# Will this change to a Trainium2 kernel pass its check?

The kernel runs 3 model parts in a row (internvit, dcn, santa) on the 8 cores of one Trainium2 chip. It is written with Tile and Bass and kept as a source tree under src/, which a build step joins into one file. The check builds it, runs it in the instruction-level simulator with the race detector on, and compares the outputs with a reference. The source before the change passes.

## The change

~~~diff
--- a/src/common/arena.py
+++ b/src/common/arena.py
@@ -3,6 +3,7 @@
 from src.common.types import BF16, F32, P
 SLOTS, SLOT_BYTES = 15, 8192
 CONST_BYTES = 1536
+LATE_SLOTS, LATE_AT = 4, 8192
 RING_AT = 0
 CONST_AT = RING_AT + SLOTS * SLOT_BYTES
 WORK_AT = CONST_AT + CONST_BYTES
@@ -17,9 +18,10 @@
         assert base + TOTAL <= nc.sbuf_usable_end
         self.base = base
         self.ring = [self._at(f"ring{i}", [SLOT_BYTES // 2], BF16, RING_AT + i * SLOT_BYTES) for i in range(SLOTS)]
+        self.ring += [self._at(f"ring{SLOTS + i}", [SLOT_BYTES // 2], BF16, WORK_AT + LATE_AT + i * SLOT_BYTES) for i in range(LATE_SLOTS)]
         self.pp = [nc.alloc_psum_tensor(f"pp{i}", [P, 2, 512], F32) for i in range(4)]
-    def over_ring(self, name, free, dtype, slot):
-        return self._at(name, free, dtype, RING_AT + slot * SLOT_BYTES)
+    def over_slots(self, layer, places, slot, n=1):
+        return self.place(layer, places, RING_AT + slot * SLOT_BYTES, n * SLOT_BYTES)
     def _at(self, name, free, dtype, offset):
         return self.nc.alloc_sbuf_tensor_at(name, [P, *free], dtype, offset=self.base + offset)
     def place(self, layer, places, area=WORK_AT, limit=WORK_BYTES):
--- a/src/common/stream.py
+++ b/src/common/stream.py
@@ -1,28 +1,28 @@
-from src.common.arena import SLOTS
 class Stream:
     def __init__(self, tc, arena):
         self.arena = arena
-        self.sems = [tc.alloc_semaphore(f"ring_{i}") for i in range(SLOTS)]
-        self.loads, self.index, self.next, self.marks = [], {}, 0, {}
-    def plan(self, loads):
-        for key, parts in loads:
-            self.index[key] = len(self.loads)
-            self.loads.append(parts)
+        self.sems = [tc.alloc_semaphore(f"slot_{i}") for i in range(len(arena.ring))]
+        self.keys, self.loads, self.slots, self.marks = [], {}, {}, {}
+        self.next = 0
+    def plan(self, loads, slots):
+        for (key, parts), slot in zip(loads, slots, strict=True):
+            self.keys.append(key)
+            self.loads[key], self.slots[key] = parts, slot
     def slot(self, key):
-        return self.arena.ring[self.index[key] % SLOTS]
+        return self.arena.ring[self.slots[key]]
     def view(self, key, part=0):
         at = 0
-        for i, (_, (a, b)) in enumerate(self.loads[self.index[key]]):
+        for i, (_, (a, b)) in enumerate(self.loads[key]):
             if i == part:
                 return self.slot(key)[:, at : at + a * b].rearrange("p (a b) -> p a b", a=a)
             at += a * b
     def issue(self, flow, upto, credit=None):
         flow.sp.wait(credit)
-        while self.next <= self.index[upto]:
-            key = next(k for k, i in self.index.items() if i == self.next)
-            sem = self.sems[self.next % SLOTS]
-            for part, (src, _) in enumerate(self.loads[self.next]):
-                self.marks[key] = flow.load(flow.sp, sem, self.view(key, part), src)
+        last = self.keys.index(upto)
+        while self.next <= last:
+            key = self.keys[self.next]
+            for part, (src, _) in enumerate(self.loads[key]):
+                self.marks[key] = flow.load(flow.sp, self.sems[self.slots[key]], self.view(key, part), src)
             flow.finish(self.marks[key], self.slot(key))
             self.next += 1
     def ready(self, lane, key):
--- a/src/dcn/cross1.py
+++ b/src/dcn/cross1.py
@@ -1,15 +1,28 @@
 from src.dcn import config as cfg
 from src.dcn.cross0 import four, product
 from src.common.types import ACT, ALU, BF16, LOG_EXP, P
-def turn_rows(k, f, m, turn):
-    nc = k.nc
-    for i, t in enumerate((m.y0A, m.y0B)):
+def turn_rows(k, f, d, vm, y0a):
+    nc, pp = k.nc, k.arena.pp
+    banks = [pp[3][:, i, :].bitcast(BF16) for i in range(2)]
+    free = [None, None]
+    for b in range(5):
+        bank = banks[b % 2]
+        f.pe.wait(free[b % 2])
         for j in range(8):
-            ins = nc.tensor.transpose(turn[64 * i : 64 * i + 64, j * P : (j + 1) * P], t[:, j, :], k.c.ident[:])
-    t = f.pe.tick(ins)
-    f.act.wait(t)
-    f.finish(f.act.tick(nc.scalar.copy(m.y0r[:], turn)), m.y0r, m.y0A, m.y0B, k.arena.pp[3], k.c.ident)
-def run(k, d, vm):
+            if b < 4:
+                for r in range(2):
+                    ins = nc.tensor.transpose(bank[64 * r : 64 * r + 64, j * P : (j + 1) * P], d.yT[:, 2 * b + r, j, :], k.c.ident[:])
+            else:
+                h, c = j // 4, j % 4 * P
+                ins = nc.tensor.transpose(bank[64 * h : 64 * h + 64, c : c + P], vm.y0B[:, j, :], k.c.ident[:])
+        t = f.pe.tick(ins)
+        lane, copy = (f.dve, nc.vector.tensor_copy) if b % 2 else (f.act, nc.scalar.copy)
+        lane.wait(t)
+        free[b % 2] = lane.tick(copy(y0a[:, b, :], bank)) if b < 4 else lane.tick(copy(vm.y0r[:], bank[:, 0:512]))
+    f.finish(free[0], vm.y0r, y0a, pp[3])
+    f.finish(free[1], y0a, pp[3])
+    f.finish(t, d.yT, vm.y0B, k.c.ident)
+def run(k, d, vm, s):
     nc, pp = k.nc, k.arena.pp
     with k.flows.section("dcn_cross1") as f:
         nc.scalar.preload_act_table_set(LOG_EXP)
@@ -46,8 +59,7 @@
             f.act.wait(tm, sm)
             pm = f.act.tick(nc.scalar.copy(xp[:], turn))
             f.finish(pm, xp, x1, x2)
-        k.stream.issue(f, "sd3", z)
-        turn_rows(k, f, vm, pp[3][:, 0, :].bitcast(BF16))
+        turn_rows(k, f, d, vm, s.y0a)
         f.finish(pm, pp[0], pp[1], pp[2], d.own, d.cols2)
         f.finish(tm, k.c.identf, k.stream.slot("c1"), k.stream.slot("d23"))
 
--- a/src/dcn/plan.py
+++ b/src/dcn/plan.py
@@ -1,10 +1,6 @@
 from src.common.types import BF16, F32
 PLACES = {
     "yT": ([8, 8, 64], BF16, 0),
-    "x1allA": ([8, 2, 256], BF16, 8192),
-    "x1allB": ([8, 2, 256], BF16, 16384),
-    "h1allA": ([8, 2, 256], BF16, 24576),
-    "h1allB": ([8, 2, 256], BF16, 32768),
     "x1hA": ([2, 256], BF16, 49152),
     "own": ([8, 2, 64], BF16, 55296),
     "x1A": ([2, 256], F32, 57344),
@@ -31,11 +27,19 @@
     "h2allA": ([8, 256], BF16, 79872),
     "h2allB": ([8, 256], BF16, 83968),
 }
-LATER = {
+OVER_UP = {
+    "x1allA": ([8, 2, 256], BF16, 0),
+    "x1allB": ([8, 2, 256], BF16, 8192),
+    "h1allA": ([8, 2, 256], BF16, 16384),
+    "h1allB": ([8, 2, 256], BF16, 24576),
+}
+OVER_C0 = {
     "x2A": ([2, 256], F32, 0),
     "x2B": ([2, 256], F32, 2048),
     "xpA": ([2, 256], F32, 4096),
     "xpB": ([2, 256], F32, 6144),
+}
+LATER = {
     "h2A": ([256], BF16, 45056),
     "h2B": ([256], BF16, 45568),
     "y1": ([4, 256], BF16, 47104),
--- a/src/internvit/attend.py
+++ b/src/internvit/attend.py
@@ -22,6 +22,8 @@
         f.dve.wait(m)
         self.free[u] = f.dve.tick(nc.vector.tensor_reduce(v.mneg[:, s % 2, qb, 64:65], buf[:], AX.XY, ALU.max, negate=True))
         self.units += 1
+    def projected(self, f):
+        return (f.pe.sem, f.pe.n, f.pe.section)
     def max_row(self, f, s):
         half, h = STAGES[s]
         v, nc = self.v, self.k.nc
@@ -67,20 +69,18 @@
         a = slice(64 * h, 64 * h + 64)
         f.dve.wait(self.inverse, self.summed[s])
         self.mixfree[s % 2] = f.dve.tick(nc.vector.tensor_mul(out[a, :], self.mixbanks[s % 2][a, :], v.rc[a, s % 2, :]))
-    def stage(self, f, s, ahead, before=None, beside=None):
+    def stage(self, f, s, ahead, before=None):
         for kb in range(cfg.KB):
             self.last = kb
             self.score(f, s, kb)
             if ahead and kb in UNITS_AT:
                 self.max_unit(f, s + 1, UNITS_AT.index(kb))
-            if before is not None and kb in (2, 4):
-                self.invert(f, s - 1, kb // 2 - 1)
-            if before is not None and kb == 5:
+            if before is not None and kb in (1, 3):
+                self.invert(f, s - 1, kb // 2)
+            if before is not None and kb == 4:
                 self.divide(f, s - 1, before)
             if kb == cfg.KB - 1 and ahead:
                 self.max_row(f, s + 1)
-            if beside:
-                beside(kb)
             if kb:
                 self.mix(f, s, kb - 1)
         self.mix(f, s, cfg.KB - 1)
--- a/src/internvit/enter.py
+++ b/src/internvit/enter.py
@@ -40,6 +40,7 @@
         f.pe.wait(*proj.done[0, 0])
         proj.spread(0, 1, pp[1][:, 1, :], proj.heads(0, 1, pp[1][:, 1, :], xb))
         att.max_unit(f, 0, 3)
+        k.stream.issue(f, "sd0", att.projected(f))
         att.max_row(f, 0)
         att.mixfree = [proj.done[1, 1][1], proj.done[0, 1][1]]
         f.pe.wait(*proj.done["v", 1], proj.done[0, 1][0])
--- a/src/internvit/half_b.py
+++ b/src/internvit/half_b.py
@@ -1,5 +1,6 @@
 from src.internvit import config as cfg
 from src.internvit.norm2 import Half
+from src.common.pe import warm
 from src.common.types import BF16, P, wide
 def prepare(k, f, v, m, psum):
     nc = k.nc
@@ -18,23 +19,20 @@
     pp = k.arena.pp
     with k.flows.section("vit_half_b") as f:
         xb = prepare(k, f, v, m, pp[3][:, 1, :].bitcast(BF16).rearrange("p (k q) -> p k q", k=8))
+        att.stage(f, 3, False, v.mixb)
+        att.invert(f, 3, 0)
+        att.invert(f, 3, 1)
         a = Half(k, f, v, m, "A", pp[0][:, 1, 0:128])
-        bank = pp[0][:, 0, :].rearrange("p (k q) -> p k q", k=8)
-        def beside(kb):
-            if kb in (4, 5, 6, 7):
-                a.project(bank, range(2 * kb - 8, 2 * kb - 6))
-        att.stage(f, 3, False, v.mixb, beside)
-        o = a.projected
+        o = a.project(pp[0][:, 0, :].rearrange("p (k q) -> p k q", k=8))
+        att.divide(f, 3, v.mixb)
         f.dve.wait(xb)
         a.residual()
-        att.invert(f, 3, 0)
-        att.invert(f, 3, 1)
         a.mean()
-        att.divide(f, 3, v.mixb)
         f.finish(att.mixfree[1], v.mixb, v.rc, pp[1])
         f.finish(att.exps[att.blocks - 1], pp[2])
         a.center()
         a.variance()
+        warm(k, pp[3][:, 0, :], 60)
         a.finish()
         a.carry()
         f.finish(o, k.stream.slot("wo0"), k.stream.slot("wo1"))
--- a/src/internvit/mlp.py
+++ b/src/internvit/mlp.py
@@ -1,13 +1,14 @@
 from src.internvit import config as cfg
 from src.internvit.feed import Up, down
 from src.internvit.norm2 import Half
+from src.common.pe import warm
 from src.common.types import ALU, GELU, wide
 def first(k, v, m):
     nc, pp = k.nc, k.arena.pp
     with k.flows.section("vit_mlp_a") as f:
         b = Half(k, f, v, m, "B", pp[3][:, 1, 0:128])
         o = b.project(pp[3][:, 0, :].rearrange("p (k q) -> p k q", k=8))
-        k.stream.issue(f, "su2", o)
+        k.stream.issue(f, "sd2", o)
         f.finish(o, v.gotB, k.stream.slot("wo0"), k.stream.slot("wo1"))
         b.residual()
         up = Up(k, f, m, "A")
@@ -38,11 +39,17 @@
             up.part(g)
             up.gelu(g)
         fold(f)
-        f.finish(up.done[3], m.hB, *(k.stream.slot(f"up{j}") for j in range(4)))
+        warm(k, k.arena.pp[2][:, 0, :], 40)
+        f.pool.wait(up.done[3])
+        add(k, f, m, "A")
+        m0 = up.done[3]
+        f.finish(m0, m.hB, *(k.stream.slot(f"up{j}") for j in range(4)))
         f.finish(up.out[3], m.hid, k.late.cols, k.arena.pp[0], k.arena.pp[1])
+        f.end(k.arena.pp[2], k.c.ones, lanes=("pe",))
 def second_down(k, m):
     with k.flows.section("vit_down_b") as f:
         done = down(k, f, m, k.arena.pp[3], None)
+        k.stream.issue(f, "sd3", done)
         share(k, f, m, "B", k.arena.pp[3], done, None)
 def share(k, f, m, h, pair, done, carried):
     nc = k.nc
@@ -56,8 +63,10 @@
     o = f.dve.tick(nc.vector.tensor_add(c[:], c[:], x2[:]))
     f.finish(o, c, x2, pair, k.late.cols)
     f.finish(done, m.hid, *(k.stream.slot(f"down{j}") for j in range(4)))
-def total(k, m, h):
-    with k.flows.section("vit_total" + h) as f:
-        c, g, y = (getattr(m, n + h) for n in ("c", "g", "y0"))
-        f.finish(f.pool.tick(k.nc.gpsimd.tensor_tensor(y[:], c[:], g[:], ALU.add)), c, g, y)
+def add(k, f, m, h):
+    c, g, y = (getattr(m, n + h) for n in ("c", "g", "y0"))
+    f.finish(f.pool.tick(k.nc.gpsimd.tensor_tensor(y[:], c[:], g[:], ALU.add)), c, g, y)
+def total(k, m):
+    with k.flows.section("vit_total_b") as f:
+        add(k, f, m, "B")
 
--- a/src/internvit/plan.py
+++ b/src/internvit/plan.py
@@ -32,13 +32,13 @@
     "mneg": ([2, 4, 72], BF16, 76512),
 }
 MLP = {
-    "hA": ([2, 8, 64], BF16, 8192),
-    "xhA": ([8, 64], BF16, 12288),
-    "xhB": ([8, 64], BF16, 13312),
-    "sqA": ([8, 64], BF16, 14336),
-    "sqB": ([8, 64], BF16, 15360),
-    "rsA": ([64], F32, 16384),
-    "rsB": ([64], F32, 16640),
+    "hA": ([2, 8, 64], BF16, 79872),
+    "xhA": ([8, 64], BF16, 81920),
+    "xhB": ([8, 64], BF16, 82944),
+    "sqA": ([8, 64], BF16, 83968),
+    "sqB": ([8, 64], BF16, 84992),
+    "rsA": ([64], F32, 86016),
+    "rsB": ([64], F32, 86272),
     "x2A": ([8, 64], F32, 40960),
     "cA": ([8, 64], F32, 43008),
     "x2B": ([8, 64], F32, 45056),
@@ -48,7 +48,7 @@
     "hid": ([16, 128], BF16, 51200),
     "y0A": ([8, 64], BF16, 59392),
     "y0B": ([8, 64], BF16, 60416),
-    "y0r": ([1024], BF16, 61440),
+    "y0r": ([512], BF16, 61440),
     "hB": ([2, 8, 64], BF16, 67584),
     "ob": ([8], F32, 77664),
     "db": ([8], F32, 77696),
--- a/src/santa/mlp.py
+++ b/src/santa/mlp.py
@@ -4,7 +4,7 @@
     f.pool.wait(mark)
     f.finish(f.pool.tick(k.nc.gpsimd.tensor_copy(s.y1c[:], d.y1[:])), s.y1c, d.y1)
     f.sp.wait(mark)
-def run(k, s, d):
+def run(k, s, d, m):
     nc, pp = k.nc, k.arena.pp
     with k.flows.section("santa_mlp") as f:
         rows = spread(k, f, s, pp[2])
--- a/src/santa/plan.py
+++ b/src/santa/plan.py
@@ -1,15 +1,5 @@
 from src.common.types import BF16, F32
 PLACES = {
-    "yall": ([8, 2, 192], BF16, 8192),
-    "got0": ([8, 192], BF16, 14336),
-    "got1": ([8, 192], BF16, 17408),
-    "st3all": ([8, 3, 6], F32, 20480),
-    "tt": ([4, 192], F32, 24576),
-    "h": ([16, 192], BF16, 27648),
-    "mr": ([2, 192], F32, 33792),
-    "hid": ([8, 192], BF16, 35328),
-    "mv": ([3, 2], F32, 38400),
-    "rs": ([3], F32, 38432),
     "part0": ([8, 192], BF16, 51200),
     "part1": ([8, 192], BF16, 54272),
     "y2a": ([256], BF16, 57344),
@@ -17,4 +7,20 @@
     "y1c": ([4, 256], BF16, 58368),
     "bd": ([256], BF16, 72640),
 }
+OVER_UP = {
+    "yall": ([8, 2, 192], BF16, 0),
+    "got0": ([8, 192], BF16, 6144),
+    "got1": ([8, 192], BF16, 9216),
+    "st3all": ([8, 3, 6], F32, 12288),
+    "tt": ([4, 192], F32, 16384),
+    "h": ([16, 192], BF16, 19456),
+    "mr": ([2, 192], F32, 25600),
+    "hid": ([8, 192], BF16, 27136),
+    "mv": ([3, 2], F32, 30208),
+    "rs": ([3], F32, 30240),
+}
+ROWS_Y0A = {"y0a": ([4, 1024], BF16, 0)}
+ROWS_Y0B = {"every0": ([8, 512], BF16, 0)}
+ROWS_Y1 = {"every1": ([8, 4, 256], BF16, 0)}
+ROWS_Y2 = {"every2": ([8, 256], BF16, 0), "every3": ([8, 256], BF16, 4096)}
 
--- a/src/schedule.py
+++ b/src/schedule.py
@@ -18,24 +18,26 @@
     sem, ins = k.tc.alloc_semaphore, k.ins
     k.sems = SimpleNamespace(x=[sem(f"x{i}") for i in range(4)], own=[sem(f"own{i}") for i in range(2)], w=[sem(f"w{i}") for i in range(3)], early=sem("early"), late=sem("late"), tail=sem("tail"))
     consts.make(k)
-    k.stream.plan(vit.loads(ins) + dcn.loads(ins) + santa.loads(ins))
-    place = k.arena.place
+    k.stream.plan(vit.loads(ins) + dcn.loads(ins) + santa.loads(ins), [*range(19), 0, 1, 6])
+    place, over = k.arena.place, k.arena.over_slots
     v, m, d, s = place("vit", vplan.ENTER), place("mlp", vplan.MLP), place("dcn", dplan.PLACES), place("santa", splan.PLACES)
-    vars(d).update(vars(place("dcn2", dplan.LATER)))
+    more = [(d, place("dcn2", dplan.LATER)), (d, over("dcn3", dplan.OVER_UP, 2, 4)), (d, over("dcn4", dplan.OVER_C0, 10))]
+    more += [(s, over("santa2", splan.OVER_UP, 2, 4)), (s, over("rows0", splan.ROWS_Y0A, 11)), (s, over("rows1", splan.ROWS_Y0B, 7))]
+    more += [(s, over("rows2", splan.ROWS_Y1, 8, 2)), (s, over("rows3", splan.ROWS_Y2, 10))]
+    for layer, tensors in more:
+        vars(layer).update(vars(tensors))
     k.early = Pack(k, vit.EARLY, v.pk0, v.cols0, v.cols0b)
     k.late = Pack(k, vit.LATE, v.pk1, v.cols1)
     k.tail = Pack(k, dcn.COLUMNS + santa.COLUMNS, d.pk2, d.cols2)
-    over = k.arena.over_ring
-    s.every0, s.every1, s.every2 = over("every0", [8, 1024], BF16, 10), over("every1", [8, 4, 256], BF16, 7), over("every2", [8, 256], BF16, 12)
-    s.every3 = k.arena.over_ring("every3", [8, 256], BF16, 13)
     k.pid, k.spid = k.nc.vector.partition_id(), k.nc.sync.partition_id()
     return v, m, d, s
 def store(k, s, i):
     o = k.outs[i]
     rows = lambda out, in_: k.nc.sync.dma_start(out=out, in_=in_, cond=k.spid == 0)
     if i == 0:
-        for half in range(2):
-            rows(o.rearrange("(h r q) c -> h q r c", h=2, r=8)[half], s.every0[64 * half : 64 * half + 64])
+        rows(o[0:512, :].rearrange("(b p) c -> p b c", p=P), s.y0a[:])
+        for h in range(2):
+            rows(o[512:1024, 512 * h : 512 * h + 512].rearrange("(r q) c -> q r c", r=8), s.every0[64 * h : 64 * h + 64])
     elif i == 1:
         for b in range(4):
             rows(o.rearrange("(b p) (r c) -> b p r c", p=P, r=8)[b], s.every1[:, :, b, :])
@@ -61,9 +63,8 @@
         vmlp.first(k, v, m)
         pair(line, m.hB[:, 1], m.hB[:, 0])
         pair(line, m.gA[:], m.sA[:])
-        vmlp.total(k, m, "A")
+        vmlp.second_up(k, m, lambda f: weights.load_rows(k, f, d, (s.bd, santa.N + "b_down")), lambda f: weights.fold(k, f))
         line.landed(line.gather(d.yT[:], m.y0A[:], "R p k j -> S p R k j"), d.yT[:])
-        vmlp.second_up(k, m, lambda f: weights.load_rows(k, f, d, (s.bd, santa.N + "b_down")), lambda f: weights.fold(k, f))
         cross0.run(k, d)
         for h in "AB":
             for n in ("x1", "h1"):
@@ -71,17 +72,17 @@
                 line.landed(line.gather(t[:], src[:], "R p m c -> S p R m c"), t[:])
         vmlp.second_down(k, m)
         pair(line, m.gB[:], m.sB[:])
-        vmlp.total(k, m, "B")
-        cross1.run(k, d, m)
+        vmlp.total(k, m)
+        cross1.run(k, d, m, s)
         for h in "AB":
             for n, pattern in (("stall", "R p b c -> S p R b c"), ("h2all", "R p c -> S p R c")):
                 t, src = getattr(d, n + h), getattr(d, n[:2] + h)
                 line.landed(line.gather(t[:], src[:], pattern), t[:])
-        line.to_first(lambda r: s.every0[:, r], m.y0r[:], s.every0)
         finish.run(k, d)
         line.landed(line.gather(s.st3all[:], d.st3[:], "R p b c -> S p R b c"), s.st3all[:])
         line.landed(line.gather(s.yall[:], d.y1T[:], "R p m t -> S p R m t"), s.yall[:])
-        smlp.run(k, s, d)
+        smlp.run(k, s, d, m)
+        line.to_first(lambda r: s.every0[:, r], m.y0r[:], s.every0)
         line.to_first(lambda r: s.every1[:, r], s.y1c[:], s.every1)
         store(k, s, 0)
         store(k, s, 1)
~~~

## Review

The change places several tiles over slots and reorders the work in half_b and mlp. The schedule decides which sections run in which order. In what order do sections and gathers stand before the change?

~~~text
$ cat -n src/schedule.py | sed -n '1,80p'
1	from types import SimpleNamespace
2	from src.common import consts
3	from src.common.params import Pack
4	from src.common.types import BF16, P
5	from src.dcn import config as dcn
6	from src.dcn import cross0, cross1, finish, weights
7	from src.dcn import plan as dplan
8	from src.internvit import config as vit
9	from src.internvit import enter, half_b, ln1
10	from src.internvit import mlp as vmlp
11	from src.internvit import plan as vplan
12	from src.internvit.attend import Attend
13	from src.santa import config as santa
14	from src.santa import mlp as smlp
15	from src.santa import plan as splan
16	from src.santa.down import reduce
17	def setup(k):
18	    sem, ins = k.tc.alloc_semaphore, k.ins
19	    k.sems = SimpleNamespace(x=[sem(f"x{i}") for i in range(4)], own=[sem(f"own{i}") for i in range(2)], w=[sem(f"w{i}") for i in range(3)], early=sem("early"), late=sem("late"), tail=sem("tail"))
20	    consts.make(k)
21	    k.stream.plan(vit.loads(ins) + dcn.loads(ins) + santa.loads(ins))
22	    place = k.arena.place
23	    v, m, d, s = place("vit", vplan.ENTER), place("mlp", vplan.MLP), place("dcn", dplan.PLACES), place("santa", splan.PLACES)
24	    vars(d).update(vars(place("dcn2", dplan.LATER)))
25	    k.early = Pack(k, vit.EARLY, v.pk0, v.cols0, v.cols0b)
26	    k.late = Pack(k, vit.LATE, v.pk1, v.cols1)
27	    k.tail = Pack(k, dcn.COLUMNS + santa.COLUMNS, d.pk2, d.cols2)
28	    over = k.arena.over_ring
29	    s.every0, s.every1, s.every2 = over("every0", [8, 1024], BF16, 10), over("every1", [8, 4, 256], BF16, 7), over("every2", [8, 256], BF16, 12)
30	    s.every3 = k.arena.over_ring("every3", [8, 256], BF16, 13)
31	    k.pid, k.spid = k.nc.vector.partition_id(), k.nc.sync.partition_id()
32	    return v, m, d, s
33	def store(k, s, i):
34	    o = k.outs[i]
35	    rows = lambda out, in_: k.nc.sync.dma_start(out=out, in_=in_, cond=k.spid == 0)
36	    if i == 0:
37	        for half in range(2):
38	            rows(o.rearrange("(h r q) c -> h q r c", h=2, r=8)[half], s.every0[64 * half : 64 * half + 64])
39	    elif i == 1:
40	        for b in range(4):
41	            rows(o.rearrange("(b p) (r c) -> b p r c", p=P, r=8)[b], s.every1[:, :, b, :])
42	    else:
43	        rows(o[0:P, :].rearrange("p (r c) -> p r c", r=8), s.every2[:])
44	        rows(o[P:192, :].rearrange("p (r c) -> p r c", r=8), s.every3[0:64])
45	def arrivals(v, m, d, s):
46	    return [v.mrall, v.gotA, v.gotB, *(getattr(m, n + h) for n in "hg" for h in "AB"), d.yT, d.x1allA, d.h1allA, d.x1allB, d.h1allB, d.stallA, d.stallB, d.h2allA, d.h2allB, s.st3all, s.yall, s.every0, s.every1, s.got0, s.got1, s.every2, s.every3]
47	def pair(line, out, mine):
48	    line.landed(line.to_sibling(out, mine), out)
49	def run(k):
50	    v, m, d, s = setup(k)
51	    pp, tiles = k.arena.pp, arrivals(v, m, d, s)
52	    att = Attend(k, v, (pp[0], pp[3]), [pp[2][:, i, :] for i in range(2)], [pp[1][:, i, :] for i in range(2)])
53	    with k.x.line(len(tiles), [t[:] for t in tiles]) as line:
54	        ln1.statistics(k, v)
55	        line.landed(line.gather(v.mrall[:], v.mr[:], "R p c -> S p R c"), v.mrall[:])
56	        enter.run(k, v, att)
57	        line.landed(enter.to_owners(line, v.mixa, v.gotA), v.gotA[:])
58	        half_b.run(k, v, m, att)
59	        line.landed(enter.to_owners(line, v.mixb, v.gotB), v.gotB[:])
60	        pair(line, m.hA[:, 1], m.hA[:, 0])
61	        vmlp.first(k, v, m)
62	        pair(line, m.hB[:, 1], m.hB[:, 0])
63	        pair(line, m.gA[:], m.sA[:])
64	        vmlp.total(k, m, "A")
65	        line.landed(line.gather(d.yT[:], m.y0A[:], "R p k j -> S p R k j"), d.yT[:])
66	        vmlp.second_up(k, m, lambda f: weights.load_rows(k, f, d, (s.bd, santa.N + "b_down")), lambda f: weights.fold(k, f))
67	        cross0.run(k, d)
68	        for h in "AB":
69	            for n in ("x1", "h1"):
70	                t, src = getattr(d, f"{n}all{h}"), getattr(d, ("x1h" if n == "x1" else n) + h)
71	                line.landed(line.gather(t[:], src[:], "R p m c -> S p R m c"), t[:])
72	        vmlp.second_down(k, m)
73	        pair(line, m.gB[:], m.sB[:])
74	        vmlp.total(k, m, "B")
75	        cross1.run(k, d, m)
76	        for h in "AB":
77	            for n, pattern in (("stall", "R p b c -> S p R b c"), ("h2all", "R p c -> S p R c")):
78	                t, src = getattr(d, n + h), getattr(d, n[:2] + h)
79	                line.landed(line.gather(t[:], src[:], pattern), t[:])
80	        line.to_first(lambda r: s.every0[:, r], m.y0r[:], s.every0)
~~~

The placement shows up as numbers in the plan files. Which vit and mlp tiles lie at which offsets of the work area, next to the new late slots at 8192 to 40960?

~~~text
$ cat -n src/internvit/plan.py | sed -n '1,57p'
1	from src.common.types import BF16, F32
2	ENTER = {
3	    "xs": ([8, 1024], BF16, 0),
4	    "xn": ([3, 1024], BF16, 16384),
5	    "xnT": ([8, 1024], BF16, 22528),
6	    "xl": ([1024], BF16, 16384),
7	    "pT": ([4, 512], BF16, 0),
8	    "rc": ([2, 512], F32, 4096),
9	    "wraw": ([3, 8, 128], BF16, 38912),
10	    "ws": ([3, 8, 128], BF16, 45056),
11	    "qa": ([2, 1024], BF16, 51200),
12	    "ka": ([2, 1024], BF16, 55296),
13	    "va": ([2, 8, 128], BF16, 59392),
14	    "mixa": ([512], BF16, 63488),
15	    "mixb": ([512], BF16, 64512),
16	    "gotA": ([8, 64], BF16, 65536),
17	    "gotB": ([8, 64], BF16, 66560),
18	    "xo": ([1024], BF16, 67584),
19	    "xb": ([8, 128], F32, 69632),
20	    "pk0": ([128], BF16, 73728),
21	    "pk1": ([128], BF16, 73984),
22	    "cols0": ([18], F32, 74496),
23	    "cols0b": ([18], BF16, 74592),
24	    "cols1": ([80], F32, 74656),
25	    "vrow": ([128], BF16, 75168),
26	    "cqk": ([2], F32, 75424),
27	    "cqs": ([1], F32, 75456),
28	    "cv": ([128], F32, 75488),
29	    "st6": ([2, 6], F32, 76000),
30	    "mr": ([2], F32, 76064),
31	    "mrall": ([8, 2], F32, 76096),
32	    "mneg": ([2, 4, 72], BF16, 76512),
33	}
34	MLP = {
35	    "hA": ([2, 8, 64], BF16, 8192),
36	    "xhA": ([8, 64], BF16, 12288),
37	    "xhB": ([8, 64], BF16, 13312),
38	    "sqA": ([8, 64], BF16, 14336),
39	    "sqB": ([8, 64], BF16, 15360),
40	    "rsA": ([64], F32, 16384),
41	    "rsB": ([64], F32, 16640),
42	    "x2A": ([8, 64], F32, 40960),
43	    "cA": ([8, 64], F32, 43008),
44	    "x2B": ([8, 64], F32, 45056),
45	    "cB": ([8, 64], F32, 47104),
46	    "sA": ([8, 64], BF16, 49152),
47	    "sB": ([8, 64], BF16, 50176),
48	    "hid": ([16, 128], BF16, 51200),
49	    "y0A": ([8, 64], BF16, 59392),
50	    "y0B": ([8, 64], BF16, 60416),
51	    "y0r": ([1024], BF16, 61440),
52	    "hB": ([2, 8, 64], BF16, 67584),
53	    "ob": ([8], F32, 77664),
54	    "db": ([8], F32, 77696),
55	    "gA": ([8, 64], BF16, 77824),
56	    "gB": ([8, 64], BF16, 78848),
57	}
~~~

The loads order decides which weights land in slot 0 to 18, 0, 1 and 6. Where does src/ build the list of loads and use issue, slot, view or ready?

~~~text
$ grep -rnE 'def loads|"[a-z]+[0-9]*",|stream\.|issue|ready' src
src/main.py:14:    for n in ("c0", "c1", "d1", "d2", "d3"):
src/main.py:17:    spec.update(internvit_w_up=(None, "hbm"), internvit_b_up=("hbm",), internvit_w_down=("hbm", None))
src/internvit/config.py:13:def loads(ins):
src/internvit/norm2.py:9:        for n in ("x2", "c", "xh", "sq", "rs", "h", "s"):
src/internvit/norm2.py:15:        w = [k.stream.view("wo0"), k.stream.view("wo1")]
src/internvit/feed.py:10:        w = [k.stream.view(f"up{g // 2 * 2 + i}") for i in range(2)]
src/internvit/feed.py:26:        w = k.stream.view(f"down{j // 4}")
src/internvit/mlp.py:10:        k.stream.issue(f, "su2", o)
src/internvit/mlp.py:11:        f.finish(o, v.gotB, k.stream.slot("wo0"), k.stream.slot("wo1"))
src/internvit/mlp.py:26:        f.finish(up.done[3], m.hA, *(k.stream.slot(f"up{j}") for j in range(4)))
src/internvit/mlp.py:41:        f.finish(up.done[3], m.hB, *(k.stream.slot(f"up{j}") for j in range(4)))
src/internvit/mlp.py:51:    c, x2, s = (getattr(m, n + h) for n in ("c", "x2", "s"))
src/internvit/mlp.py:58:    f.finish(done, m.hid, *(k.stream.slot(f"down{j}") for j in range(4)))
src/internvit/mlp.py:61:        c, g, y = (getattr(m, n + h) for n in ("c", "g", "y0"))
src/internvit/half_b.py:40:        f.finish(o, k.stream.slot("wo0"), k.stream.slot("wo1"))
src/internvit/enter.py:10:        k.stream.issue(f, "su0")
src/internvit/enter.py:32:        ready = [m for marks in proj.done.values() for m in marks]
src/internvit/enter.py:33:        att.max_unit(f, 0, 0, [*ready, norm.out[5]])
src/internvit/enter.py:45:        f.pe.wait(*proj.done["v", 1], proj.done[0, 1][0])
src/internvit/qkv.py:14:    def constants(self, bank, *ready):
src/internvit/qkv.py:16:        f.pe.wait(*ready)
src/internvit/qkv.py:59:            self.done["v", half] = (f.dve.tick(ins),)
src/schedule.py:21:    k.stream.plan(vit.loads(ins) + dcn.loads(ins) + santa.loads(ins))
src/schedule.py:23:    v, m, d, s = place("vit", vplan.ENTER), place("mlp", vplan.MLP), place("dcn", dplan.PLACES), place("santa", splan.PLACES)
src/schedule.py:24:    vars(d).update(vars(place("dcn2", dplan.LATER)))
src/schedule.py:29:    s.every0, s.every1, s.every2 = over("every0", [8, 1024], BF16, 10), over("every1", [8, 4, 256], BF16, 7), over("every2", [8, 256], BF16, 12)
src/schedule.py:30:    s.every3 = k.arena.over_ring("every3", [8, 256], BF16, 13)
src/schedule.py:69:            for n in ("x1", "h1"):
src/schedule.py:77:            for n, pattern in (("stall", "R p b c -> S p R b c"), ("h2all", "R p c -> S p R c")):
src/dcn/config.py:5:def loads(ins):
src/dcn/config.py:7:    out = [(n, [(rows("w_" + n), (16, 256))]) for n in ("c0", "d1", "c1")]
src/dcn/config.py:8:    return out + [("d23", [(rows("w_d2"), (16, 128)), (rows("w_d3"), (8, 256))])]
src/dcn/cross0.py:18:        wc, wd = k.stream.view("c0"), k.stream.view("d1")
src/dcn/cross0.py:21:            x1, x1h, h1 = (getattr(d, n + h) for n in ("x1", "x1h", "h1"))
src/dcn/cross0.py:38:        f.finish(z, d.yT, k.stream.slot("c0"), k.stream.slot("d1"))
src/dcn/finish.py:5:    xp, stall, mv, rs = (getattr(d, n + h) for n in ("xp", "stall", "mv", "rs"))
src/dcn/finish.py:23:        w3 = k.stream.view("d23", 1)
src/dcn/finish.py:28:                ready = normalize(k, f, d, h)
src/dcn/finish.py:34:            f.dve.wait(z, ready)
src/dcn/finish.py:48:        f.finish(out[3], d.y1, pp[0], pp[1], d.gn, d.bb, k.c.eps5, *(getattr(d, n + h) for n in ("xp", "stall", "mv", "rs") for h in "AB"))
(67 lines in all)
~~~

The search showed that config.py files hold the loads. How are the vit keys placed among wo, up and down in the list of loads?

~~~text
$ cat -n src/internvit/config.py | sed -n '1,18p'
1	N = "internvit_"
2	D, HID = 1024, 2048
3	KB = D // 128
4	POS = 1024
5	HALVES = 2
6	HALF = POS // HALVES
7	HEADS, HEAD = 2, 64
8	OWN = 64
9	EPS = 1e-6
10	SCALE = HEAD**-0.5
11	EARLY = [N + n for n in ("g_a", "b_a", "b_q", "b_k")]
12	LATE = [N + n for n in ("ls_a", "b_o", "g_m", "b_m", "b_up", "b_down", "ls_m")]
13	def loads(ins):
14	    rows = lambda n: ins[N + n].rearrange("(k p) c -> p k c", p=128)
15	    out = [(f"wo{j}", [(rows("w_o")[:, 4 * j : 4 * j + 4, :], (4, D))]) for j in range(2)]
16	    out += [(f"up{j}", [(rows("w_up")[:, 4 * (j % 2) : 4 * (j % 2) + 4, D * (j // 2) : D * (j // 2) + D], (4, D))]) for j in range(4)]
17	    out += [(f"down{j}", [(rows("w_down")[:, 4 * j : 4 * j + 4, :], (4, D))]) for j in range(4)]
18	    return out
~~~

In enter.py, what precedes the new issue of sd0, and which reads of xs, xn, xnT and xl remain after it?

~~~text
$ cat -n src/internvit/enter.py | sed -n '1,53p'
1	from src.internvit.ln1 import Norm1
2	from src.internvit.qkv import Project
3	from src.common.pe import warm
4	from src.common.types import BF16
5	def to_owners(line, mix, got):
6	    return line.swap(got[:], mix[:].rearrange("p (s q) -> p s q", s=8), "R p s q -> s p R q")
7	def run(k, v, att):
8	    pp = k.arena.pp
9	    with k.flows.section("vit_attention") as f:
10	        k.stream.issue(f, "su0")
11	        norm = Norm1(k, f, v, [pp[i][:, j, :].bitcast(BF16).rearrange("p (k q) -> p k q", k=8) for i in (0, 3) for j in range(2)])
12	        proj = Project(k, f, v)
13	        vbank = [pp[2][:, i, :].rearrange("p (b c) -> p b c", b=4) for i in range(2)]
14	        col = k.early.turn(f, None, pp[1][:, 0, :].bitcast(BF16))
15	        proj.scale_weights(col)
16	        proj.constants(pp[1][:, 1, :], col)
17	        warm(k, pp[2][:, 1, :], 24)
18	        for b in range(8):
19	            norm.scale(b)
20	            norm.turn(b)
21	            warm(k, pp[2][:, 1, :], 6)
22	            if b == 4:
23	                xa = [norm.out[i] for i in range(4)]
24	                f.pe.wait(proj.const, col)
25	                heads = proj.heads(1, 0, pp[1][:, 0, :], xa)
26	        proj.spread(1, 0, pp[1][:, 0, :], heads)
27	        xb = [norm.out[i] for i in range(4, 8)]
28	        proj.spread(0, 0, pp[1][:, 1, :], proj.heads(0, 0, pp[1][:, 1, :], xa))
29	        f.pe.wait(*proj.done[1, 0])
30	        proj.spread(1, 1, pp[1][:, 0, :], proj.heads(1, 1, pp[1][:, 0, :], xb))
31	        turned = k.late.turn(f, norm.out[7], pp[3][:, 1, :].bitcast(BF16))
32	        ready = [m for marks in proj.done.values() for m in marks]
33	        att.max_unit(f, 0, 0, [*ready, norm.out[5]])
34	        proj.values(0, vbank[0], xa, 0)
35	        proj.values(0, vbank[0], xa, 1)
36	        att.max_unit(f, 0, 1, [turned])
37	        proj.values(1, vbank[1], xb, 0)
38	        proj.values(1, vbank[1], xb, 1)
39	        att.max_unit(f, 0, 2)
40	        f.pe.wait(*proj.done[0, 0])
41	        proj.spread(0, 1, pp[1][:, 1, :], proj.heads(0, 1, pp[1][:, 1, :], xb))
42	        att.max_unit(f, 0, 3)
43	        att.max_row(f, 0)
44	        att.mixfree = [proj.done[1, 1][1], proj.done[0, 1][1]]
45	        f.pe.wait(*proj.done["v", 1], proj.done[0, 1][0])
46	        att.stage(f, 0, True)
47	        att.stage(f, 1, True, v.mixa)
48	        att.stage(f, 2, True, v.mixa)
49	        last = att.read[att.blocks - 1]
50	        f.finish(att.mixfree[1], v.mixa, v.rc)
51	        f.finish(att.exps[att.blocks - 1], pp[2])
52	        f.finish(att.row[3], v.qa, pp[0], pp[3])
53	        f.finish(last, pp[1], v.qa, v.ka, v.va, v.pT, v.xs, v.xn, v.xnT, v.wraw, v.ws, v.vrow, v.cqk, v.cqs, v.cv, v.mrall, v.mneg, v.cols0, v.cols0b, v.cols1, v.pk0, v.pk1, k.c.ident, k.c.ones)
~~~

How do the projections in qkv.py read xnT and mark the end of their work on the tensor engine?

~~~text
$ cat -n src/internvit/qkv.py | sed -n '1,59p'
1	from src.internvit import config as cfg
2	from src.common.types import ACT, ALU, P
3	class Project:
4	    def __init__(self, k, f, v):
5	        self.k, self.f, self.v, self.cols, self.done = k, f, v, k.early, {}
6	    def scale_weights(self, col):
7	        f, v, nc = self.f, self.v, self.k.nc
8	        self.scaled = []
9	        for lane, blocks in ((f.pool, range(0, 4)), (f.dve, range(4, 8))):
10	            lane.wait(col)
11	            for j in blocks:
12	                ins = lane.eng.tensor_scalar(v.ws[:, :, j, :], v.wraw[:, :, j, :], self.cols.col(cfg.N + "g_a", j), None, ALU.mult)
13	            self.scaled.append(lane.tick(ins))
14	    def constants(self, bank, *ready):
15	        f, v, nc, c = self.f, self.v, self.k.nc, self.k.c
16	        f.pe.wait(*ready)
17	        for i in range(2):
18	            for j in range(cfg.KB):
19	                nc.tensor.matmul(bank[:, i : i + 1], v.wraw[:, i, j, :], self.cols.colb(cfg.N + "b_a", j), start=j == 0, stop=j == cfg.KB - 1)
20	        o = bank[:, P : 2 * P]
21	        for j in range(cfg.KB):
22	            nc.tensor.matmul(o, self.cols.colb(cfg.N + "b_a", j).broadcast_to([P, P]), v.wraw[:, 2, j, :], start=j == 0, stop=False)
23	        m = f.pe.tick(nc.tensor.matmul(o, c.ones[0:1, :], v.vrow[0:1, :], start=False, stop=True))
24	        f.dve.wait(m)
25	        nc.vector.tensor_copy(v.cv[:], o)
26	        m = f.dve.tick(nc.vector.tensor_add(v.cqk[:], bank[:, 0:2], self.cols.block(cfg.N + "b_q", 2)))
27	        f.dve.wait(m)
28	        self.const = f.dve.tick(nc.vector.tensor_scalar(v.cqs[:], v.cqk[:, 0:1], cfg.SCALE, None, ALU.mult))
29	    def heads(self, i, half, bank, xt):
30	        f, v, nc = self.f, self.v, self.k.nc
31	        s = slice(half * cfg.HALF, (half + 1) * cfg.HALF)
32	        f.pe.wait(*self.scaled, *xt)
33	        for j in range(cfg.KB):
34	            ins = nc.tensor.matmul(bank, v.ws[:, i, j, :], v.xnT[:, j, s], start=j == 0, stop=j == cfg.KB - 1)
35	        return f.pe.tick(ins)
36	    def spread(self, i, half, bank, m):
37	        f, v, nc = self.f, self.v, self.k.nc
38	        s = slice(half * cfg.HALF, (half + 1) * cfg.HALF)
39	        dst, scale = (v.qa, v.ka)[i], (cfg.SCALE, 1.0)[i]
40	        b0 = v.cqs[0:64, 0:1] if i == 0 else v.cqk[0:64, 1:2]
41	        f.act.wait(m, self.const)
42	        a = f.act.tick(nc.scalar.activation(dst[0:64, 0, s], bank[0:64, :], ACT.Identity, bias=b0, scale=scale))
43	        f.dve.wait(m, self.const)
44	        d = f.dve.tick(nc.vector.tensor_scalar(dst[0:64, 1, s], bank[64:128, :], v.cqk[64:128, i : i + 1], scale, ALU.add, ALU.mult))
45	        self.done[i, half] = (a, d)
46	    def values(self, half, bank, xt, part):
47	        f, v, nc = self.f, self.v, self.k.nc
48	        f.pe.wait(*self.scaled, *xt)
49	        for b in (2 * part, 2 * part + 1):
50	            p = half * 4 + b
51	            for j in range(cfg.KB):
52	                ins = nc.tensor.matmul(bank[:, b, :], v.xnT[:, j, p * P : (p + 1) * P], v.ws[:, 2, j, :], start=j == 0, stop=j == cfg.KB - 1)
53	        m = f.pe.tick(ins)
54	        if part:
55	            f.dve.wait(m, self.const)
56	            for h in range(cfg.HEADS):
57	                c = slice(64 * h, 64 * h + 64)
58	                ins = nc.vector.tensor_add(v.va[:, h, 4 * half : 4 * half + 4, c], bank[:, :, c], v.cv[:, c].unsqueeze(1).broadcast_to([P, 4, 64]))
59	            self.done["v", half] = (f.dve.tick(ins),)
~~~

Config gives wo, up, down as loads 0 to 9 and dcn as 10 to 13; sd1, sd2 and sd3 are reused slots. New hazards include warm matmuls on pp[2] and pp[3]. What does pe.py contain?

~~~text
$ grep -rnE . src/common/pe.py
1:from src.common.types import P
2:def warm(k, bank, n):
3:    for _ in range(n):
4:        k.nc.tensor.matmul(bank[:, 0:P], k.c.ones[:], k.c.ones[:], start=True, stop=True)
~~~

In the vit mlp sections, which marks release pp[0] to pp[3], and what uses pp[2] in second_up?

~~~text
$ cat -n src/internvit/mlp.py | sed -n '1,62p'
1	from src.internvit import config as cfg
2	from src.internvit.feed import Up, down
3	from src.internvit.norm2 import Half
4	from src.common.types import ALU, GELU, wide
5	def first(k, v, m):
6	    nc, pp = k.nc, k.arena.pp
7	    with k.flows.section("vit_mlp_a") as f:
8	        b = Half(k, f, v, m, "B", pp[3][:, 1, 0:128])
9	        o = b.project(pp[3][:, 0, :].rearrange("p (k q) -> p k q", k=8))
10	        k.stream.issue(f, "su2", o)
11	        f.finish(o, v.gotB, k.stream.slot("wo0"), k.stream.slot("wo1"))
12	        b.residual()
13	        up = Up(k, f, m, "A")
14	        up.part(0)
15	        b.mean()
16	        b.center()
17	        up.part(1)
18	        b.variance()
19	        b.finish()
20	        b.carry()
21	        nc.scalar.preload_act_table_set(GELU)
22	        for g in range(4):
23	            if g > 1:
24	                up.part(g)
25	            up.gelu(g)
26	        f.finish(up.done[3], m.hA, *(k.stream.slot(f"up{j}") for j in range(4)))
27	        f.finish(b.rsm, pp[3], k.c.eps6)
28	        f.finish(b.sqm, m.xhB)
29	        f.finish(b.varied, m.xhB, m.sqB, m.rsB, k.c.ones)
30	        f.finish(b.carried, m.rsB, m.cB, m.x2B, v.xb, m.db)
31	        f.finish(up.out[3], pp[0], pp[1])
32	        share(k, f, m, "A", pp[2], down(k, f, m, pp[2], up.out), b.carried)
33	def second_up(k, m, beside, fold):
34	    with k.flows.section("vit_up_b") as f:
35	        beside(f)
36	        up = Up(k, f, m, "B")
37	        for g in range(4):
38	            up.part(g)
39	            up.gelu(g)
40	        fold(f)
41	        f.finish(up.done[3], m.hB, *(k.stream.slot(f"up{j}") for j in range(4)))
42	        f.finish(up.out[3], m.hid, k.late.cols, k.arena.pp[0], k.arena.pp[1])
43	def second_down(k, m):
44	    with k.flows.section("vit_down_b") as f:
45	        done = down(k, f, m, k.arena.pp[3], None)
46	        share(k, f, m, "B", k.arena.pp[3], done, None)
47	def share(k, f, m, h, pair, done, carried):
48	    nc = k.nc
49	    out = pair[:].rearrange("p b (m q) -> p (b m) q", m=4)
50	    ls = wide(k.late.block(cfg.N + "ls_m", cfg.KB), cfg.OWN)
51	    c, x2, s = (getattr(m, n + h) for n in ("c", "x2", "s"))
52	    f.dve.wait(done, carried)
53	    f.finish(f.dve.tick(nc.vector.tensor_mul(s[:], out[:, :, 64:128], ls)), s)
54	    t = f.dve.tick(nc.vector.tensor_mul(c[:], out[:, :, 0:64], ls))
55	    f.dve.wait(t)
56	    o = f.dve.tick(nc.vector.tensor_add(c[:], c[:], x2[:]))
57	    f.finish(o, c, x2, pair, k.late.cols)
58	    f.finish(done, m.hid, *(k.stream.slot(f"down{j}") for j in range(4)))
59	def total(k, m, h):
60	    with k.flows.section("vit_total" + h) as f:
61	        c, g, y = (getattr(m, n + h) for n in ("c", "g", "y0"))
62	        f.finish(f.pool.tick(k.nc.gpsimd.tensor_tensor(y[:], c[:], g[:], ALU.add)), c, g, y)
~~~

In half_b.py, which tiles and banks are finished under which marks around the new warm on pp[3][:, 0]?

~~~text
$ cat -n src/internvit/half_b.py | sed -n '1,45p'
1	from src.internvit import config as cfg
2	from src.internvit.norm2 import Half
3	from src.common.types import BF16, P, wide
4	def prepare(k, f, v, m, psum):
5	    nc = k.nc
6	    col = lambda n: k.late.block(cfg.N + n, 8)
7	    for j in range(cfg.KB):
8	        ins = nc.tensor.transpose(psum[:, j, :], v.xo[:, j * P : (j + 1) * P], k.c.ident[:])
9	    t = f.pe.tick(ins)
10	    nc.vector.tensor_mul(m.db[:], col("b_down"), col("ls_m"))
11	    d = f.dve.tick(nc.vector.tensor_mul(m.ob[:], col("b_o"), col("ls_a")))
12	    f.dve.wait(t, d)
13	    xb = f.dve.tick(nc.vector.tensor_add(v.xb[:], psum, wide(m.ob[:], P)))
14	    f.finish(t, v.xo)
15	    f.finish(xb, v.xb, m.ob)
16	    return xb
17	def run(k, v, m, att):
18	    pp = k.arena.pp
19	    with k.flows.section("vit_half_b") as f:
20	        xb = prepare(k, f, v, m, pp[3][:, 1, :].bitcast(BF16).rearrange("p (k q) -> p k q", k=8))
21	        a = Half(k, f, v, m, "A", pp[0][:, 1, 0:128])
22	        bank = pp[0][:, 0, :].rearrange("p (k q) -> p k q", k=8)
23	        def beside(kb):
24	            if kb in (4, 5, 6, 7):
25	                a.project(bank, range(2 * kb - 8, 2 * kb - 6))
26	        att.stage(f, 3, False, v.mixb, beside)
27	        o = a.projected
28	        f.dve.wait(xb)
29	        a.residual()
30	        att.invert(f, 3, 0)
31	        att.invert(f, 3, 1)
32	        a.mean()
33	        att.divide(f, 3, v.mixb)
34	        f.finish(att.mixfree[1], v.mixb, v.rc, pp[1])
35	        f.finish(att.exps[att.blocks - 1], pp[2])
36	        a.center()
37	        a.variance()
38	        a.finish()
39	        a.carry()
40	        f.finish(o, k.stream.slot("wo0"), k.stream.slot("wo1"))
41	        f.finish(a.rsm, pp[0], k.c.eps6)
42	        f.finish(a.sqm, m.xhA)
43	        f.finish(a.carried, m.x2A, m.cA, m.db, k.late.cols, pp[3])
44	        f.finish(a.varied, m.xhA, m.sqA, m.rsA, k.c.ones, v.gotA, k.c.ident, v.qa, v.ka, v.va, v.pT)
45	        f.finish(a.h, m.rsA)
~~~

In ln1.py, which engines read xs, xl and xn and write xn and xnT, and which marks reach the tensor engine?

~~~text
$ cat -n src/internvit/ln1.py | sed -n '1,61p'
1	import concourse.bass as bass
2	from src.internvit import config as cfg
3	from src.common.types import ACT, ALU, LOG_EXP, P
4	DVE_COPIES = (2, 4, 6)
5	def statistics(k, v):
6	    nc, ins, c = k.nc, k.ins, k.c
7	    with k.flows.section("vit_statistics") as f:
8	        xl = f.load(f.sp, k.sems.own[0], v.xl[:], ins[cfg.N + "x"][bass.ds(k.spid * P, P), :])
9	        nc.scalar.preload_act_table_set(LOG_EXP)
10	        k.early.load(f, f.act, k.sems.early)
11	        e = f.load(f.act, k.sems.early, v.vrow[0:1, :], ins[cfg.N + "b_v"].rearrange("(o c) -> o c", o=1))
12	        f.finish(e, v.pk0, v.vrow)
13	        for b in range(8):
14	            x = f.load(f.sp, k.sems.x[b % 4], v.xs[:, b, :], ins[cfg.N + "x"][b * P : (b + 1) * P, :])
15	            if b < 3:
16	                f.finish(f.load(f.sp, k.sems.w[b], v.wraw[:, b], ins[cfg.N + "w_" + "qkv"[b]].rearrange("(k p) c -> p k c", p=P)), v.wraw)
17	            if b >= 4:
18	                f.finish(x, v.xs)
19	        for i in range(2):
20	            own = f.load(f.sp, k.sems.own[1], v.xo[64 * i : 64 * i + 64, :], ins[cfg.N + "x"][bass.ds(k.spid * cfg.OWN + cfg.HALF * i, cfg.OWN), :])
21	        f.finish(own, v.xo)
22	        f.finish(k.late.load(f, f.act, k.sems.late), v.pk1)
23	        f.dve.wait(xl)
24	        for i in range(2):
25	            m = f.dve.tick(nc.vector.bn_stats(v.st6[:, i, :], v.xl[:, 512 * i : 512 * i + 512]))
26	        f.dve.wait(m)
27	        m = f.dve.tick(nc.vector.bn_aggr(v.mr[:], v.st6[:]))
28	        f.act.wait(m)
29	        m = f.act.tick(nc.scalar.activation(v.mr[:, 1:2], v.mr[:, 1:2], ACT.Ln, bias=c.eps6[:]))
30	        f.act.wait(m)
31	        m = f.act.tick(nc.scalar.activation(v.mr[:, 1:2], v.mr[:, 1:2], ACT.Exp, scale=-0.5))
32	        f.finish(m, v.mr, v.xl, v.st6, c.eps6)
33	        fixed_parts(k, f, v)
34	def fixed_parts(k, f, v):
35	    nc = k.nc
36	    nc.gpsimd.memset(v.va[:, 0, :, 64:128], 1.0)
37	    f.finish(f.pool.tick(nc.gpsimd.memset(v.va[:, 1, :, 0:64], 1.0)), v.va)
38	    nc.vector.memset(v.mneg[:], 0.0)
39	    f.finish(f.dve.tick(nc.vector.memset(v.qa[64:128, :, :], 0.0)), v.qa, v.mneg)
40	    p = f.dve.tick(nc.vector.memset(v.ka[64:128, :, :], 0.0))
41	    f.dve.wait(p)
42	    f.finish(f.dve.tick(nc.vector.memset(v.ka[64:65, :, :], 1.0)), v.ka)
43	class Norm1:
44	    def __init__(self, k, f, v, banks):
45	        self.k, self.f, self.v, self.banks = k, f, v, banks
46	        self.scaled, self.turned, self.out = {}, {}, {}
47	    def scale(self, b):
48	        f, v, nc = self.f, self.v, self.k.nc
49	        f.dve.wait(self.turned.get(b - 3))
50	        self.scaled[b] = f.dve.tick(nc.vector.tensor_scalar(v.xn[:, b % 3, :], v.xs[:, b, :], v.mrall[:, b, 0:1], v.mrall[:, b, 1:2], ALU.subtract, ALU.mult))
51	    def turn(self, b):
52	        f, v, nc, k = self.f, self.v, self.k.nc, self.k
53	        n = len(self.banks)
54	        bank = self.banks[b % n]
55	        f.pe.wait(self.scaled[b], self.out.get(b - n))
56	        for j in range(cfg.KB):
57	            ins = nc.tensor.transpose(bank[:, j, :], v.xn[:, b % 3, j * P : (j + 1) * P], k.c.ident[:])
58	        self.turned[b] = f.pe.tick(ins)
59	        lane, copy = (f.dve, nc.vector.tensor_copy) if b in DVE_COPIES else (f.act, nc.scalar.copy)
60	        lane.wait(self.turned[b])
61	        self.out[b] = lane.tick(copy(v.xnT[:, :, b * P : (b + 1) * P], bank))
~~~

In ln1.py the scale step reads xs on DVE, and qkv.py reads wraw and xnT before the mark. Does fold in weights.py use pp[2], which the new warm overwrites right after it?

~~~text
$ cat -n src/dcn/weights.py | sed -n '1,21p'
1	from src.dcn import config as cfg
2	from src.common.types import ALU, P
3	def fold(k, f):
4	    nc = k.nc
5	    for key in ("c0", "d1"):
6	        w = k.stream.view(key)
7	        k.stream.ready(f.dve, key)
8	        m = f.dve.tick(nc.vector.tensor_add(w[:, 0:8, :], w[:, 0:8, :], w[:, 8:16, :]))
9	        f.finish(m, k.stream.slot(key))
10	def load_rows(k, f, d, *more):
11	    k.tail.load(f, f.sp, k.sems.tail)
12	    rows = ((d.gn, cfg.N + "g_n"), (d.bn, cfg.N + "b_n"), (d.bd3, cfg.N + "b_d3"), *more)
13	    for t, n in rows:
14	        mark = f.load(f.sp, k.sems.tail, t[:], k.ins[n][:].partition_broadcast(P))
15	    f.finish(mark, d.pk2, *(t for t, _ in rows))
16	def columns(k, f, d, psum):
17	    nc = k.nc
18	    m = k.tail.turn(f, None, psum)
19	    f.dve.wait(m)
20	    nc.vector.tensor_scalar(d.bc0[:], k.tail.block(cfg.N + "b_c0", 2), 1.0, None, ALU.add)
21	    return f.dve.tick(nc.vector.tensor_add(d.bb[:], d.bn[:], d.bd3[:]))
~~~

In the santa folder, which keys are loaded and viewed, and which marks finish the slots?

~~~text
$ grep -rnE 'stream|out \+?=|loads|range\(|spread|finish|sp\.wait|flows\.section|pp\[' src/santa
src/santa/down.py:4:    w = [k.stream.view(f"sd{j}") for j in range(4)]
src/santa/down.py:5:    for n in range(16):
src/santa/down.py:9:        for j in range(8):
src/santa/down.py:19:            f.finish(free[n], part)
src/santa/down.py:23:    with k.flows.section("santa_reduce") as f:
src/santa/down.py:25:            t, bank = slice(b * P, b * P + n), pp[b]
src/santa/down.py:28:                for r in range(8):
src/santa/down.py:33:            m = f.dve.tick(nc.vector.tensor_add(y2[:n, :].rearrange("p (i c) -> p i c", i=2), bank[:n, :, 0:P], s.bd[:n, :].rearrange("p (i c) -> p i c", i=2)))
src/santa/down.py:34:            f.finish(m, y2, bank)
src/santa/down.py:35:        f.finish(m, s.bd)
src/santa/down.py:36:        f.finish(z, s.got0, s.got1, d.y1T, k.c.ident)
src/santa/config.py:5:def loads(ins):
src/santa/config.py:6:    rows = lambda n: ins[N + n].rearrange("(k p) c -> p k c", p=128)
src/santa/config.py:7:    out = [(f"su{j}", [(rows("w_up")[:, 4 * j : 4 * j + 4, :], (4, 1024))]) for j in range(4)]
src/santa/config.py:8:    return out + [(f"sd{j}", [(rows("w_down")[:, 2 * j : 2 * j + 2, :], (2, 2048))]) for j in range(4)]
src/santa/mlp.py:2:from src.santa.up import Norm, spread, up
src/santa/mlp.py:5:    f.finish(f.pool.tick(k.nc.gpsimd.tensor_copy(s.y1c[:], d.y1[:])), s.y1c, d.y1)
src/santa/mlp.py:6:    f.sp.wait(mark)
src/santa/mlp.py:9:    with k.flows.section("santa_mlp") as f:
src/santa/mlp.py:10:        rows = spread(k, f, s, pp[2])
src/santa/mlp.py:12:        hid = up(k, f, s, norm, [pp[i // 2][:, i % 2, :].rearrange("p (m q) -> p m q", m=2) for i in range(4)])
src/santa/mlp.py:14:        z, last = down(k, f, s, hid, [pp[2 + i // 2][:, i % 2, :] for i in range(4)])
src/santa/mlp.py:15:        f.finish(hid[-1], pp[0], pp[1], s.tt, s.mr, s.mv, s.rs, s.yall, s.st3all, k.tail.cols, k.c.eps5)
src/santa/mlp.py:16:        f.finish(last[0], pp[2], pp[3])
src/santa/mlp.py:17:        f.finish(last[1], pp[2], pp[3])
src/santa/mlp.py:18:        f.finish(z, s.hid, s.h, k.c.identf, *(k.stream.slot(f"s{n}{j}") for n in "ud" for j in range(4)))
src/santa/up.py:3:def spread(k, f, s, bank):
src/santa/up.py:5:    for b in range(3):
src/santa/up.py:14:    for i in range(2):
src/santa/up.py:15:        for b in range(3):
src/santa/up.py:22:    def __init__(self, k, f, s, spread):
src/santa/up.py:23:        self.k, self.f, self.s, self.spread, self.h = k, f, s, spread, {}
src/santa/up.py:27:        f.dve.wait(self.spread, self.h.get(j - 4))
src/santa/up.py:35:    w = [k.stream.view(f"su{j}") for j in range(4)]
src/santa/up.py:38:    for j in range(12):
src/santa/up.py:41:        for m in range(8):
src/santa/up.py:43:    for j in range(12, 16):
src/santa/up.py:45:    out = []
src/santa/up.py:46:    for bank in range(4):
src/santa/up.py:48:            for j in range(12, 16):
~~~

In weights.py lines 3 to 9 fold touches slots c0 and d1 on DVE and no bank. santa/config.py gives eight keys, so 10 + 4 + 8 = 22 loads meet 19 + 3 = 22 slots. Feed.py and cross0.py were not read beyond grep lines. Does the changed kernel pass the check?

## Verdict

1. su1, su2, su3 and sd0 take slots 15 to 18, work bytes 8192 to 40960, over xs, xl, xn, xnT and the first 2048 bytes of wraw. SP waits for the PE count after max_unit(0, 3). PE is then past every heads and values call, whose waits cover DVE reads of xs (ln1.py:50) and both scaled marks (qkv.py:32). Closed.
2. sd1 and sd2 wait for the last wo matmul, sd3 for down's last matmul over slot 6. Closed.
3. Peers' x1all and h1all land in slots 2 to 5. y0A was sent before second_up; Pool now waits for up.done[3] first, and cross0 of a peer needs yT. Closed, taking up.done[3] as the last matmul's mark, likely from feed.py.
4. The unticked warm matmuls write pp[3] and pp[2] after the last PE tick. fold uses no bank, and later PE writes follow in order. This weighs most; likely harmless.

Forecast: passes.

## The check

~~~text
tile_stack_internvit_dcn_santa.py: 33 modules, 1309 lines
Relative error of output 0 in the simulator: 2.823e-03
Relative error of output 1 in the simulator: 4.413e-03
Relative error of output 2 in the simulator: 5.022e-03
1 passed
~~~

## What the pass rests on

The check passed, with relative errors of 0.0028 to 0.0050. Open: feed.py was not read. Is up.done[3] the tensor engine's mark after the last matmul that reads slots up0 to up3, so that Pool's wait covers all reads of slots 2 to 5?

~~~text
$ cat -n src/internvit/feed.py | sed -n '1,31p'
1	from src.internvit import config as cfg
2	from src.common.types import ACT, P
3	class Up:
4	    def __init__(self, k, f, m, half):
5	        self.k, self.f, self.m, self.done, self.out = k, f, m, {}, {}
6	        self.h = getattr(m, "h" + half)
7	        self.banks = [k.arena.pp[g // 2][:, g % 2, :].rearrange("p (m q) -> p m q", m=4) for g in range(4)]
8	    def part(self, g):
9	        k, f, nc = self.k, self.f, self.k.nc
10	        w = [k.stream.view(f"up{g // 2 * 2 + i}") for i in range(2)]
11	        for i in range(4):
12	            c = (g % 2 * 4 + i) * P
13	            for j in range(cfg.KB):
14	                ins = nc.tensor.matmul(self.banks[g][:, i, :], w[j // 4][:, j % 4, c : c + P], self.h[:, :, j, :], start=j == 0, stop=j == cfg.KB - 1)
15	        self.done[g] = f.pe.tick(ins)
16	    def gelu(self, g):
17	        f, nc = self.f, self.k.nc
18	        f.act.wait(self.done[g])
19	        for i in range(4):
20	            ins = nc.scalar.activation(self.m.hid[:, 4 * g + i, :], self.banks[g][:, i, :], ACT.Gelu_apprx_tanh, bias=self.k.late.col(cfg.N + "b_up", 4 * g + i))
21	        self.out[g] = f.act.tick(ins)
22	def down(k, f, m, pair, hid):
23	    nc = k.nc
24	    out = pair[:].rearrange("p b (m q) -> p (b m) q", m=4)
25	    for j in range(16):
26	        w = k.stream.view(f"down{j // 4}")
27	        if hid:
28	            f.pe.wait(hid[j // 4])
29	        for i in range(8):
30	            ins = nc.tensor.matmul(out[:, i, :], w[:, j % 4, i * P : (i + 1) * P], m.hid[:, j, :], start=j == 0 and i % 4 == 0, stop=j == 15, skip_group_check=True)
31	    return f.pe.tick(ins)
~~~

In cross0.py, does the section that yields x1h and h1 read any tile written by second_up of another core, besides yT?

~~~text
$ cat -n src/dcn/cross0.py | sed -n '1,38p'
1	import concourse.bass as bass
2	from src.dcn import config as cfg
3	from src.dcn import weights
4	from src.common.types import ACT, ALU, BF16, P
5	def product(k, f, bank, w, rhs, n):
6	    for m in range(2):
7	        for j in range(n):
8	            ins = k.nc.tensor.matmul(bank[:, m, :], w[:, j, m * P : (m + 1) * P], rhs(j), start=j == 0, stop=j == n - 1)
9	    return f.pe.tick(ins)
10	def four(ap):
11	    return ap.rearrange("p (r q) -> p r q", r=4)
12	def run(k, d):
13	    nc, pp = k.nc, k.arena.pp
14	    with k.flows.section("dcn_cross0") as f:
15	        const = weights.columns(k, f, d, pp[0][:, 0, :].bitcast(BF16))
16	        f.dve.wait(const)
17	        own = f.dve.tick(nc.vector.tensor_copy(d.own[:], d.yT[:, :, bass.ds((k.pid % 4) * 2, 2), :]))
18	        wc, wd = k.stream.view("c0"), k.stream.view("d1")
19	        marks = []
20	        for i, h in enumerate("AB"):
21	            x1, x1h, h1 = (getattr(d, n + h) for n in ("x1", "x1h", "h1"))
22	            zc, zd = (pp[j][:, i, :].rearrange("p (m q) -> p m q", m=2) for j in (2, 1))
23	            rhs = lambda j: d.yT[:, 4 * i : 4 * i + 4, j, :]
24	            z = product(k, f, zc, wc, rhs, 8)
25	            f.dve.wait(z, own)
26	            for m in range(2):
27	                ins = nc.vector.scalar_tensor_tensor(four(x1[:, m, :]), four(zc[:, m, :]), d.bc0[:, m : m + 1], d.own[:, 4 * i : 4 * i + 4, m, :], ALU.add, ALU.mult)
28	                f.act.wait(f.dve.tick(ins))
29	                xm = f.act.tick(nc.scalar.copy(x1h[:, m, :], x1[:, m, :]))
30	            f.finish(xm, x1, x1h)
31	            z = product(k, f, zd, wd, rhs, 8)
32	            f.act.wait(z, const)
33	            for m in range(2):
34	                ins = nc.scalar.activation(h1[:, m, :], zd[:, m, :], ACT.Relu, bias=k.tail.col(cfg.N + "b_d1", m))
35	            hm = f.act.tick(ins)
36	            f.finish(hm, h1)
37	        f.finish(hm, pp[0], pp[1], pp[2], d.own, d.bc0, d.bb, d.bn, d.bd3, d.pk2, d.cols2, k.c.ident)
38	        f.finish(z, d.yT, k.stream.slot("c0"), k.stream.slot("d1"))
~~~

How does second_up stand in the changed file, and does the line of the wait occur once?

~~~text
$ cat -n src/internvit/mlp.py | sed -n '32,54p'
32	        f.finish(up.out[3], pp[0], pp[1])
33	        share(k, f, m, "A", pp[2], down(k, f, m, pp[2], up.out), b.carried)
34	def second_up(k, m, beside, fold):
35	    with k.flows.section("vit_up_b") as f:
36	        beside(f)
37	        up = Up(k, f, m, "B")
38	        for g in range(4):
39	            up.part(g)
40	            up.gelu(g)
41	        fold(f)
42	        warm(k, k.arena.pp[2][:, 0, :], 40)
43	        f.pool.wait(up.done[3])
44	        add(k, f, m, "A")
45	        m0 = up.done[3]
46	        f.finish(m0, m.hB, *(k.stream.slot(f"up{j}") for j in range(4)))
47	        f.finish(up.out[3], m.hid, k.late.cols, k.arena.pp[0], k.arena.pp[1])
48	        f.end(k.arena.pp[2], k.c.ones, lanes=("pe",))
49	def second_down(k, m):
50	    with k.flows.section("vit_down_b") as f:
51	        done = down(k, f, m, k.arena.pp[3], None)
52	        k.stream.issue(f, "sd3", done)
53	        share(k, f, m, "B", k.arena.pp[3], done, None)
54	def share(k, f, m, h, pair, done, carried):
~~~

feed.py line 15 makes up.done[3] the tensor engine's mark after the last up matmul, and cross0.py reads yT but no tile of another core's second_up. mlp.py line 43 occurs once. Does the check fail when Pool's add no longer waits for that mark?

The wait at line 43 of mlp.py holds Pool's sum y0A until this core's last matmul on up0 to up3 in slots 2 to 5 has finished. Peers compute x1h and h1 from yT, which needs this y0A, and write them into x1all and h1all in the same slots. Without the wait y0A depends on cA and gA, not on these matmuls, so nothing orders a peer's remote write after this core's reads of up0 to up3 in vit_up_b. A data race on slots 2 to 5 should result.

~~~diff
--- a/src/internvit/mlp.py
+++ b/src/internvit/mlp.py
@@ -40,7 +40,6 @@
             up.gelu(g)
         fold(f)
         warm(k, k.arena.pp[2][:, 0, :], 40)
-        f.pool.wait(up.done[3])
         add(k, f, m, "A")
         m0 = up.done[3]
         f.finish(m0, m.hB, *(k.stream.slot(f"up{j}") for j in range(4)))
~~~

The build should succeed, and the race detector should report a data race (RaceCondition) between a peer's remote write of x1allA and a matmul of vit_up_b that reads ring2.

~~~text
tile_stack_internvit_dcn_santa.py: 33 modules, 1308 lines
E   concourse.bass_interp.WorkerRaceCondition: Worker process crashed during simulation: 1 (exit code 1), 2 (exit code 1), 3 (exit code 1), 5 (exit code 1), 6 (exit code 1), 7 (exit code 1), 8 (exit code 1)
E   Worker 1 raised bass_rust.RaceCondition: Multi-core race on timed_kernel/dcn3_x1allA_220: prior op issued by core 0, current op issued by core 2 (detected on core 0)
E   WRITE(timed_kernel/dcn3_x1allA_220) without proper synchronization with prior op READ(timed_kernel/ring2_96) which is core 0 PE instruction #857, but this WRITE is only synchronized with core 0 PE instructions through #855.
E   Prior Instruction I-2001 :  PE Matmult out=[dt.float32@pp0_set:[[1024, 128], [1, 128]]] in=[dt.bfloat16@timed_kernel/mlp_hB_179_set+64:[[1024, 128], [512, 2], [1, 64]], dt.bfloat16@timed_kernel/ring2_96_set+1024:[[4096, 128], [1, 128]]] start_tensor_calc=False stop_tensor_calc=False tile_size=(128, 128) tile_position=(0, 0)  layer=timed_kernel
E   Current Instruction I-2300 :  PL RemoteDMABroadcastHostgenTriggerAnt wait:S[act0]>=16 out=[dt.bfloat16@timed_kernel/dcn3_x1allA_220_set:[[4096, 128], [1, 4096]]] in=[dt.bfloat16@timed_kernel/dcn_x1hA_185_set:[[512, 128], [1, 512]]] contiguous_bytes=1024 remote_sem=154 remote_sem_name=collective_7_88 local_sem_update=SyncUpdate(sync_type='semaphore', id=171, ant_name='DMAHOSTGEN0_88', update_mode='sem-add-imm', update_value=16, update_reg=None) src_stride_d=0 src_stride_i=262144 src_stride_j=0 dst_stride_s=1024 dst_stride_i=262144 dst_stride_j=0 dim_i=128 dim_j=1 dst_shared=False cce=0 cce_dtype=0 replica_group_size=8 port_peer_only=False  layer=timed_kernel
E   Prior READ AP: PhysicalAccessPattern(ap=[[4096, 128], [1, 128]], offset=1024, dtype=dt.bfloat16, dynamic_ap_info=None, memref='timed_kernel/ring2_96', memsetref='timed_kernel/ring2_96_set', shape_register=None, bass_ap=None)
E   Current WRITE AP: PhysicalAccessPattern(ap=[[4096, 128], [1, 512]], offset=1024, dtype=dt.bfloat16, dynamic_ap_info=None, memref='timed_kernel/dcn3_x1allA_220', memsetref='timed_kernel/dcn3_x1allA_220_set', shape_register=None, bass_ap=None)
E   Shadow view of prior READ:655
E   Shadow view of current WRITE:1112
E   Prior Instruction Traceback:
E     File "test_sim_stack_internvit_dcn_santa.py", line 1161, in test_tile_stack_internvit_dcn_santa
E       _rtest()
E     File "test_sim_stack_internvit_dcn_santa.py", line 867, in test_tile_stack_internvit_dcn_santa
E       _ret = tile_stack_internvit_dcn_santa_kernel(tc, ins, outs)
E     File "src/main.py:23, in tile_stack_internvit_dcn_santa_kernel
E       schedule__run(k)
E     File "src/schedule.py:66, in schedule__run
E       internvit_mlp__second_up(k, m, lambda f: dcn_weights__load_rows(k, f, d, (s.bd, santa_config__N + "b_down")), lambda f: dcn_weights__fold(k, f))
E     File "src/internvit/mlp.py:39, in internvit_mlp__second_up
E       up.part(g)
E     File "src/internvit/feed.py:14, in part
E       ins = nc.tensor.matmul(self.banks[g][:, i, :], w[j // 4][:, j % 4, c : c + common_types__P], self.h[:, :, j, :], start=j == 0, stop=j == internvit_config__KB - 1)
E   Current Instruction Traceback:
E     File "test_sim_stack_internvit_dcn_santa.py", line 1161, in test_tile_stack_internvit_dcn_santa
E       _rtest()
E     File "test_sim_stack_internvit_dcn_santa.py", line 867, in test_tile_stack_internvit_dcn_santa
E       _ret = tile_stack_internvit_dcn_santa_kernel(tc, ins, outs)
E     File "src/main.py:23, in tile_stack_internvit_dcn_santa_kernel
E       schedule__run(k)
E     File "src/schedule.py:72, in schedule__run
E       line.landed(line.gather(t[:], src[:], "R p m c -> S p R m c"), t[:])
E     File "src/common/exchange.py:13, in gather
E       return sem, self.cc.remote_dma_broadcast_einops(out, mine, remote_sem=sem, repeat=pattern)
E     File "concourse/tile.py", line 989, in remote_dma_broadcast_einops
E     File "concourse/bass.py", line 830, in remote_dma_broadcast_einops
E   (The other workers' errors are in this exception's `raised`, and on stderr.)
1 failed
~~~

## Why

OVER_UP in src/dcn/plan.py, placed by src/schedule.py, puts x1allA to h1allB over slots 2 to 5, which hold up0 to up3. In src/internvit/mlp.py, f.pool.wait(up.done[3]) holds Pool's sum y0A until the last up matmul of vit_up_b; peers compute x1 and h1 from the yT gathered from y0A. The changed kernel passed; with that wait alone removed, the detector reported core 2's write to x1allA racing with core 0's matmul read of ring2. The runs do not isolate the other slots, the SP waits before sd0, sd2 and sd3, the place of the every0 send, or the warm matmuls.

Where x1allA shared bytes with up0, the version that held y0A until after the up reads passed and the one without that wait raced; before the change the two shared no bytes, and the earlier y0A passed.

Read before the verdict: src/schedule.py:1-80, src/internvit/plan.py:1-57, src/internvit/config.py:1-18, src/internvit/enter.py:1-53, src/internvit/qkv.py:1-59, src/internvit/mlp.py:1-62, src/internvit/half_b.py:1-45, src/internvit/ln1.py:1-61, src/dcn/weights.py:1-21.
